# Will this change to a Trainium2 kernel pass its check?

The kernel runs 4 model parts in a row (deberta, vae, musicgen, opt350) on the 8 cores of one Trainium2 chip. It is written with Tile and Bass and kept as a source tree under src/, which a build step joins into one file. The check builds it, runs it in the instruction-level simulator with the race detector on, and compares the outputs with a reference. The source before the change passes.

## The change

~~~diff
--- a/src/deberta/attention.py
+++ b/src/deberta/attention.py
@@ -5,8 +5,8 @@
 ALU, ACT = mybir.AluOpType, mybir.ActivationFunctionType
 LOWEST = -3.0e38
 UNITS = 5 * HEADS
-EARLY = 3
-STEPS = ("score", "top", "neg", "exp", "turn_a", "turn_b", "keep_a", "keep_b", "mix", "out", "turn_out", "send")
+EARLY = 4
+STEPS = ("score", "top", "neg", "exp", "turn_a", "turn_b", "keep_a", "keep_b", "mix", "inv", "out", "turn_out", "send")
 class Attention:
     def __init__(self, k, d):
         self.k, self.d, self.nc, self.arena = k, d, k.nc, k.arena
@@ -103,13 +103,15 @@
         self.at["mix"][u] = self.pe.up(mm)
     def mixed(self, u):
         return self.scores(u)[:, TOKENS:TOKENS + 64]
+    def invert(self, u):
+        small = self.d.small
+        self.dve.after(self.act, self.at["exp"][u])
+        self.at["inv"][u] = self.dve.up(self.nc.vector.reciprocal(small[:, u, 3:4], small[:, u, 2:3]))
     def out(self, u):
         d, (h, i) = self.d, divmod(u, 5)
         inv = d.small[:, u, 3:4]
-        self.dve.after(self.act, self.at["exp"][u])
-        self.dve.up(self.nc.vector.reciprocal(inv, d.small[:, u, 2:3]))
         self.dve.after(self.pe, self.at["mix"][u])
-        self.dve.after(self.dve)
+        self.dve.after(self.dve, self.at["inv"][u])
         self.at["out"][u] = self.dve.up(self.nc.vector.tensor_scalar(d.mix[:, i, 64 * h:64 * h + 64], self.mixed(u), inv, None, ALU.mult))
     def send(self, u):
         h, i = divmod(u, 5)
@@ -136,6 +138,8 @@
             self.exp(n - 1)
         if n >= 2:
             self.turn(n - 2)
+        if live(3):
+            self.invert(n - 3)
         if live(4):
             self.out(n - 4)
         if live(2):
--- a/src/schedule.py
+++ b/src/schedule.py
@@ -42,12 +42,14 @@
     vectors = [(n, k.ins[prefix + n] if n != "time" else k.ins[prefix + n][0, :]) for n in names]
     return Params(k, layer, vectors, PARAMS + 512 * slot, k.side)
 def after_norm(k, m, e):
+    musicgen.load(k, m, "mem", "co", "up")
     edges.load(k, e)
     k.consts.load_rest(k.side)
     k.vp = params(k, "v", "vae_", VAE_VECTORS, 1)
     k.mp = params(k, "m", "musicgen_", MUSICGEN_VECTORS, 2)
     k.op = params(k, "o", "opt350_", OPT_VECTORS, 3)
 def between(k, m, o):
+    musicgen.load(k, m, "down")
     opt350.load(k, o, "k_past")
     k.consts.cast()
     for p in (k.vp, k.mp, k.op):
@@ -88,10 +90,9 @@
         deberta.project_and_mix(k, d)
         k.stream.hold(d.gotB[64:128])
         vae.load(k, e, "c2", *"kvqo")
+        musicgen.load(k, m, "ck", "cv", "q", "k", "v", "o", "cq")
         k.dp.turn(7)
         deberta.feed_forward(k, d, lambda: after_norm(k, m, e), lambda: between(k, m, o))
-        k.stream.hold(e.norms[0].got[:])
-        musicgen.load(k, m, "ck", "cv", "q", "k", "v", "o", "cq", "mem", "co", "up", "down")
         vae.run(k, e, d.y0T, beside_vae(k, d, e, m, o))
         k.stream.hold(e.rows[:])
         opt350.load(k, o, "down")
~~~

## Review

The diff splits the musicgen.load call in src/schedule.py into three earlier calls, drops the hold on e.norms[0].got that stood right before it, and splits the reciprocal from out in src/deberta/attention.py. The changed schedule comes first: which loads, holds and phases stand around the moved calls?

~~~text
$ cat -n src/schedule.py | sed -n '1,80p'
1	from contextlib import ExitStack
2	from src.common import tables
3	from src.common.arena import Arena
4	from src.common.consts import Consts
5	from src.common.map import PARAMS
6	from src.common.params import Params
7	from src.common.section import Sections
8	from src.common.stream import Stream
9	from src.common.warm import keep_warm
10	from src.deberta import ffn
11	from src.deberta import layer as deberta
12	from src.deberta import load as deberta_load
13	from src.deberta.config import VECTORS as DEBERTA_VECTORS
14	from src.deberta.plan import Plan as DebertaPlan
15	from src.musicgen import embed, mlp
16	from src.musicgen import layer as musicgen
17	from src.musicgen.config import VECTORS as MUSICGEN_VECTORS
18	from src.musicgen.plan import Plan as MusicgenPlan
19	from src.opt350 import attention as opt_attention
20	from src.opt350 import layer as opt350
21	from src.opt350.config import VECTORS as OPT_VECTORS
22	from src.opt350.plan import Plan as OptPlan
23	from src.vae import attention as vae_attention
24	from src.vae import edges
25	from src.vae import layer as vae
26	from src.vae.config import VECTORS as VAE_VECTORS
27	from src.vae.plan import Plan as VaePlan
28	class Kernel:
29	    def __init__(self, tc, ins, outs, stack):
30	        self.tc, self.nc, self.ins, self.outs = tc, tc.nc, ins, outs
31	        self.arena = Arena(tc, stack)
32	        self.consts = Consts(self.nc, self.arena, 0)
33	        self.sections = Sections(tc, self.nc)
34	        self.stream = Stream(tc, self.nc.sync, "stream", 12)
35	        self.start = Stream(tc, self.nc.scalar, "start", 2)
36	        self.side = Stream(tc, self.nc.gpsimd, "side", 4)
37	    def read_index(self):
38	        self.parity_v = self.nc.vector.partition_id() % 2
39	        self.rank_g = self.nc.gpsimd.partition_id()
40	        self.parity_g = self.rank_g % 2
41	def params(k, layer, prefix, names, slot):
42	    vectors = [(n, k.ins[prefix + n] if n != "time" else k.ins[prefix + n][0, :]) for n in names]
43	    return Params(k, layer, vectors, PARAMS + 512 * slot, k.side)
44	def after_norm(k, m, e):
45	    edges.load(k, e)
46	    k.consts.load_rest(k.side)
47	    k.vp = params(k, "v", "vae_", VAE_VECTORS, 1)
48	    k.mp = params(k, "m", "musicgen_", MUSICGEN_VECTORS, 2)
49	    k.op = params(k, "o", "opt350_", OPT_VECTORS, 3)
50	def between(k, m, o):
51	    opt350.load(k, o, "k_past")
52	    k.consts.cast()
53	    for p in (k.vp, k.mp, k.op):
54	        p.turn(7)
55	def beside_vae(k, d, e, m, o):
56	    def first():
57	        ffn.turn_back(k, d)
58	        k.stream.hold(e.norms[0].got[:])
59	        opt350.load(k, o, "v_past")
60	    def second():
61	        embed.keys_of_memory(k, m)
62	        k.stream.hold(e.norms[1].got[:])
63	        opt350.load(k, o, "q", "k", "v", "o")
64	    def fourth():
65	        k.stream.hold(e.got_v[:])
66	        opt350.load(k, o, "up")
67	    return first, second, lambda: opt_attention.turn_keys(k, o), fourth
68	def last_stores(k, m, e, only):
69	    vae_attention.store_output(k, e, only)
70	    musicgen.store_output(k, m)
71	def run(tc, ins, outs):
72	    with ExitStack() as stack:
73	        stack.enter_context(tc.manual_schedule())
74	        k = Kernel(tc, ins, outs, stack)
75	        nc = k.nc
76	        d, e, m, o = DebertaPlan(k.arena), VaePlan(k.arena), MusicgenPlan(k.arena), OptPlan(k.arena)
77	        k.read_index()
78	        k.consts.load_eye(k.start)
79	        deberta_load.first(k, d)
80	        keep_warm(k, 4, 8, k.consts.ones)
~~~

Lines 44-67 give after_norm, between and beside_vae, all on their old form; the print stops at line 80, before the moved call. MusicgenPlan is imported from src.musicgen.plan at line 18. Where does that plan place the tiles mem, co, up, down, ck, cv, q, k, v, o and cq that now load earlier?

~~~text
$ cat -n src/musicgen/plan.py | sed -n '1,60p'
1	from src.common.arena import BF, F32
2	from src.common.map import MUSICGEN_DOWN, MUSICGEN_WEIGHTS, MUSICGEN_WORK
3	from src.musicgen.config import DIM, HB, HID, KB, MB, MEM, T, TAIL
4	class Plan:
5	    def __init__(self, arena):
6	        at, o = arena.place, MUSICGEN_WEIGHTS
7	        self.w = {n: at(f"m_w_{n}", [128, KB, 128], BF, o + 2_048 * i) for i, n in enumerate(("q", "k", "v", "cq"))}
8	        o += 8_192
9	        self.w |= {n: at(f"m_w_{n}", [128, MB, 128], BF, o + 1_536 * i) for i, n in enumerate(("ck", "cv"))}
10	        o += 3_072
11	        self.w |= {n: at(f"m_w_{n}", [128, KB, DIM], BF, o + 16_384 * i) for i, n in enumerate(("o", "co"))}
12	        o += 32_768
13	        self.w["up"] = at("m_w_up", [128, KB, HID], BF, o)
14	        self.mem = at("m_mem", [128, MEM], BF, o + 8_192)
15	        self.memT = at("m_memT", [128, MB, T], BF, o + 9_728)
16	        self.ckT = at("m_ckT", [128, T], BF, o + 11_264)
17	        self.cv = at("m_cv", [128, 128], BF, o + 11_520)
18	        self.w["down"] = at("m_w_down", [128, HB, DIM], BF, MUSICGEN_DOWN)
19	        o = MUSICGEN_WORK
20	        self.x = at("m_x", [T, DIM], F32, o)
21	        self.xn = at("m_xn", [T, DIM], BF, o + 4_096)
22	        self.hT = at("m_hT", [128, KB, T], BF, o + 6_144)
23	        o += 8_192
24	        self.qT = at("m_qT", [128, T], BF, o)
25	        self.kT = at("m_kT", [128, T], BF, o + 256)
26	        self.v = at("m_v", [128, 128], BF, o + 512)
27	        self.s = at("m_s", [T, 2, T], F32, o + 768)
28	        self.p = at("m_p", [T, 2, T], BF, o + 1_792)
29	        self.pT = at("m_pT", [T, 2, T], BF, o + 2_304)
30	        self.mix = [at(f"m_mix{i}", [128, T], BF, o + 2_816 + 256 * i) for i in range(2)]
31	        self.got = [at(f"m_got{i}", [128, 8, T], BF, o + 3_328 + 2_048 * i) for i in range(2)]
32	        self.small = at("m_small", [128, 24], F32, o + 7_424)
33	        self.soft = at("m_soft", [128, 4, 2], F32, o + 7_520)
34	        o += 7_552
35	        self.hid = at("m_hid", [128, HB, T], BF, o)
36	        self.part = at("m_part", [T, DIM], BF, o + 1_024)
37	        self.tail = at("m_tail", [128, KB, TAIL], BF, o + 3_072)
38	        self.got_tail = at("m_got_tail", [128, 8, KB * TAIL], BF, o + 3_456)
39	        self.xT_tail = at("m_xT_tail", [128, KB, TAIL], F32, o + 6_528)
40	        o += 7_296
41	        self.got_rows = at("m_got_rows", [128, DIM], BF, o)
42	        self.y2_mine = at("m_y2_mine", [16, DIM], BF, MUSICGEN_WORK + 6_144)
43	        self.y2 = at("m_y2", [128, DIM], BF, MUSICGEN_WORK + 4_096)
~~~

The memory map named at src/schedule.py line 5 is src/common/map.py, and placements in the plans depend on its constants. Which constants does it define, and which offsets do they carry for the regions of the four layers?

~~~text
$ grep -rnE '^[A-Z_, ]+ = |^from src.common.map|def load|def hold|def after|def up' src
src/opt350/config.py:1:B, DIM, HID, PAST = 24, 1024, 512, 128
src/opt350/config.py:2:KB, HB = DIM // 128, HID // 128
src/opt350/config.py:3:SCALE = 0.125
src/opt350/config.py:4:VECTORS = ("b_q", "b_k", "b_v", "b_o", "g_a", "b_a", "b_up", "b_down", "g_m", "b_m")
src/opt350/config.py:5:CORES = ("core_a", "core_b", "hbm")
src/opt350/config.py:6:SPEC = {f"opt350_w_{n}": (None, CORES) for n in ("q", "k", "v", "up")}
src/opt350/tail.py:6:ALU, ACT = mybir.AluOpType, mybir.ActivationFunctionType
src/opt350/layer.py:3:def load(k, o, *names):
src/opt350/plan.py:2:from src.common.map import OPT_DOWN, OPT_TURNED, OPT_WEIGHTS, OPT_WORK
src/opt350/attention.py:5:ALU, ACT = mybir.AluOpType, mybir.ActivationFunctionType
src/deberta/config.py:1:TOKENS, DIM, HIDDEN = 1280, 768, 3072
src/deberta/config.py:2:KB = DIM // 128
src/deberta/config.py:3:HB = HIDDEN // 128
src/deberta/config.py:4:HEADS, HEAD = 3, 64
src/deberta/config.py:5:MINE = 160
src/deberta/config.py:6:HALF = 80
src/deberta/config.py:7:QUERIES = 640
src/deberta/config.py:8:WINDOW = TOKENS + 1024
src/deberta/config.py:9:VECTORS = ("b_o", "g_a", "b_a", "b_down", "g_m", "b_m", "b_up")
src/deberta/config.py:10:SPEC = {
src/deberta/plan.py:2:from src.common.map import DEBERTA_DOWN, DEBERTA_TOKENS, DEBERTA_UP, VAE_WORK
src/deberta/attention.py:5:ALU, ACT = mybir.AluOpType, mybir.ActivationFunctionType
src/deberta/attention.py:6:LOWEST = -3.0e38
src/deberta/attention.py:7:UNITS = 5 * HEADS
src/deberta/attention.py:8:EARLY = 3
src/deberta/attention.py:9:STEPS = ("score", "top", "neg", "exp", "turn_a", "turn_b", "keep_a", "keep_b", "mix", "out", "turn_out", "send")
src/deberta/ffn.py:6:ALU, ACT = mybir.AluOpType, mybir.ActivationFunctionType
src/deberta/ffn.py:7:PARTS = ((0, 3), (3, 6))
src/deberta/qkv.py:5:ALU, ACT = mybir.AluOpType, mybir.ActivationFunctionType
src/deberta/qkv.py:6:CHUNKS = ((0, 512), (512, 1024), (1024, 1280))
src/musicgen/config.py:1:T, DIM, MEM = 128, 1024, 768
src/musicgen/config.py:2:KB, MB = DIM // 128, MEM // 128
src/musicgen/config.py:3:HID = 512
src/musicgen/config.py:4:HB = HID // 128
src/musicgen/config.py:5:SCALE = 0.125
src/musicgen/config.py:6:TAIL = 24
src/musicgen/config.py:7:VECTORS = ("g_a", "b_a", "g_c", "b_c", "g_m", "b_m")
src/musicgen/config.py:8:CORES = ("core_a", "core_b", "hbm")
src/musicgen/config.py:9:SPEC = {f"musicgen_w_{n}": (None, CORES) for n in ("q", "k", "v", "cq", "ck", "cv", "up")} | {"musicgen_w_down": (CORES, None)}
src/musicgen/layer.py:3:def load(k, m, *names):
(107 lines in all)
~~~

Lines 5-18 place q, k, v and cq from MUSICGEN_WEIGHTS, then ck and cv at 8192, o and co at 11264, up at 44032, mem at 52224, and down at MUSICGEN_DOWN; the grep printed 40 of 107 lines and did not show the map constants. What are MUSICGEN_WEIGHTS, MUSICGEN_DOWN and the other region starts?

~~~text
$ cat -n src/common/map.py | sed -n '1,40p'
1	PARAMS = 5_376
2	EDGES = 7_424
3	VAE_WEIGHTS = 7_936
4	MUSICGEN_WORK = VAE_WEIGHTS
5	OPT_WORK = 33_408
6	DEBERTA_UP = VAE_WEIGHTS + 40_960
7	OPT_WEIGHTS = DEBERTA_UP
8	MUSICGEN_DOWN = OPT_WEIGHTS + 16_384
9	DEBERTA_DOWN = DEBERTA_UP + 36_864
10	VAE_WORK = DEBERTA_DOWN
11	DEBERTA_TOKENS = DEBERTA_DOWN + 36_864
12	OPT_DOWN = DEBERTA_TOKENS
13	OPT_TURNED = DEBERTA_TOKENS + 8_192
14	HOME_1 = DEBERTA_TOKENS + 18_432
15	DEBERTA_HEADS = DEBERTA_TOKENS + 30_720
16	MUSICGEN_WEIGHTS = DEBERTA_HEADS
~~~

The first read of src/schedule.py names DebertaPlan at line 14, the layer still running when the moved loads start. The map constants DEBERTA_DOWN, DEBERTA_TOKENS, DEBERTA_UP and VAE_WORK are imported at src/deberta/plan.py line 2. Which deberta tiles lie where, and which share bytes with the musicgen weights?

~~~text
$ cat -n src/deberta/plan.py | sed -n '1,60p'
1	from src.common.arena import BF, F32
2	from src.common.map import DEBERTA_DOWN, DEBERTA_TOKENS, DEBERTA_UP, VAE_WORK
3	from src.deberta.config import HALF, HB, KB, MINE, QUERIES, TOKENS, WINDOW
4	class Plan:
5	    def __init__(self, arena):
6	        at = arena.place
7	        self.w_up = [at(f"d_w_up{i}", [128, KB, 768], BF, DEBERTA_UP + 9_216 * i) for i in range(4)]
8	        self.w_down = [at(f"d_w_down{i}", [128, 6, KB * 128], BF, DEBERTA_DOWN + 9_216 * i) for i in range(4)]
9	        o = DEBERTA_TOKENS
10	        self.xT = at("d_xT", [128, KB, TOKENS], BF, o)
11	        self.x = [at(f"d_x{i}", [128, KB * 128], BF, o + 15_360 + 1_536 * i) for i in range(10)]
12	        self.s = [at(f"d_s{i}", [128, TOKENS], F32, o + 15_360 + 5_120 * i) for i in range(2)]
13	        self.p = [at(f"d_p{i}", [128, TOKENS], BF, o + 25_600 + 2_560 * i) for i in range(2)]
14	        o += 30_720
15	        self.w_qkv = [at(f"d_w_{n}", [128, KB, 192], BF, o + 2_304 * i) for i, n in enumerate("qkv")]
16	        o += 6_912
17	        self.kT = [at(f"d_kT{i}", [128, TOKENS], BF, o + 2_560 * i) for i in range(2)]
18	        o += 5_120
19	        self.qT = [at(f"d_qT{i}", [128, QUERIES], BF, o + 1_280 * i) for i in range(2)]
20	        self.v = at("d_v", [128, TOKENS // 128, 192], BF, o + 2_560)
21	        self.mix = at("d_mix", [128, 5, 192], BF, o + 6_400)
22	        o += 8_320
23	        self.win = [at(f"d_win{h}", [128, WINDOW], BF, o + 4_608 * h) for h in range(3)]
24	        o += 13_824
25	        self.pT = [at(f"d_pT{i}", [128, 10, 128], BF, o + 2_560 * i) for i in range(2)]
26	        self.xqT = at("d_xqT", [128, KB, QUERIES], BF, o)
27	        o += 7_680
28	        self.mixA = at("d_mixA", [128, 8, HALF], BF, o)
29	        self.mixB = at("d_mixB", [128, 8, HALF], BF, o + 1_280)
30	        self.gotA = at("d_gotA", [128, 8, HALF], BF, o + 2_560)
31	        self.gotB = at("d_gotB", [128, 8, HALF], BF, o + 3_840)
32	        o += 5_120
33	        self.small = at("d_small", [128, 15, 4], F32, o)
34	        self.b_rows = at("d_b_rows", [3, 192], BF, o + 256)
35	        self.b = at("d_b", [128, 6], F32, o + 640)
36	        o += 672
37	        self.w_oA = at("d_w_oA", [128, 4, KB * 128], BF, o)
38	        self.w_oB = at("d_w_oB", [128, 2, KB * 128], BF, o + 6_144)
39	        o += 9_216
40	        self.xoT = at("d_xoT", [128, KB, MINE], BF, o)
41	        self.end = o + 1_920
42	        o = DEBERTA_TOKENS
43	        self.z = at("d_z", [128, KB, MINE], F32, o)
44	        self.work = at("d_work", [128, KB, MINE], F32, o + 3_840)
45	        self.x1 = at("d_x1", [128, KB, MINE], F32, o + 7_680)
46	        self.x1b = at("d_x1b", [128, KB, MINE], BF, o + 13_440)
47	        o += 15_360
48	        self.sq = at("d_sq", [128, KB, MINE], BF, o + 10_240)
49	        self.zb = at("d_zb", [128, KB, MINE], BF, o + 12_160)
50	        self.hid = at("d_hid", [128, HB, MINE], BF, o)
51	        self.stat = at("d_stat", [128, 2, MINE], F32, DEBERTA_TOKENS + 11_520)
52	        self.y0T = at("d_y0T", [128, KB, MINE], BF, o + 8_320)
53	        self.y0 = at("d_y0", [HALF, 2, KB * 128], BF, o)
54	        self.home = at("d_home", [HALF, 8, 2, KB * 128], BF, VAE_WORK)
~~~

The map puts MUSICGEN_DOWN at 48896 + 16384 = 65280, length 8192, across d_w_up1 (58112 to 67328) and d_w_up2 (67328 to 76544); m_w_up covers 197376 to 205568, where part of d_mixB, d_gotA, d_gotB, d_small, d_b_rows, d_b and part of d_w_oA lie. Hazards: overwrite of w_up, w_oA or the head tiles, a blocked queue. Where does feed_forward call its two callbacks?

~~~text
$ cat -n src/deberta/ffn.py | sed -n '1,80p'
1	from concourse import mybir
2	from src.common import tables
3	from src.common.norm import normalize, round_and_square
4	from src.common.warm import keep_warm
5	from src.deberta.config import HALF, HB, KB, MINE
6	ALU, ACT = mybir.AluOpType, mybir.ActivationFunctionType
7	PARTS = ((0, 3), (3, 6))
8	def residual(k, s, m, bias, x, d):
9	    s.dve.after(s.pe)
10	    out = k.nc.vector.scalar_tensor_tensor(d.z[:, m, :], k.arena.bank(m)[:, 0:MINE], k.dp.col(bias, m), x[:, m, :], ALU.add, ALU.add)
11	    return round_and_square(k, s, d.z[:, m, :], d.zb[:, m, :], d.sq[:, m, :], s.dve.up(out))
12	def scaled(k, s, d, out, gain, bias, finished):
13	    for engine, (b0, b1), n in zip((s.act, s.dve), PARTS, finished):
14	        engine.after(s.dve, n)
15	        for b in range(b0, b1):
16	            g, h = k.dp.col(gain, b), k.dp.col(bias, b)
17	            if engine is s.act:
18	                engine.up(k.nc.scalar.activation(out[:, b, :], d.work[:, b, :], ACT.Identity, bias=h, scale=g))
19	            else:
20	                engine.up(k.nc.vector.tensor_scalar(out[:, b, :], d.work[:, b, :], g, h, ALU.mult, ALU.add))
21	def project_out(k, d):
22	    nc = k.nc
23	    with k.sections.open("d_out") as s:
24	        pe, dve = s.pe, s.dve
25	        slots = d.gotB[:].rearrange("p (j r) t -> p j (r t)", j=2)
26	        for m in range(KB):
27	            for g in range(4):
28	                nc.tensor.matmul(k.arena.bank(m)[:, 0:MINE], d.w_oA[:, g, 128 * m:128 * m + 128], d.gotA[:, 2 * g:2 * g + 2, :], start=g == 0, stop=False)
29	        pe.after(dve, dve.up(nc.vector.tensor_copy(slots[0:64, :, 160:320], slots[64:128, :, 0:160])))
30	        ready = []
31	        for m in range(KB):
32	            for j in range(2):
33	                mm = nc.tensor.matmul(k.arena.bank(m)[:, 0:MINE], d.w_oB[:, j, 128 * m:128 * m + 128], slots[:, j, 160:320], start=False, stop=j == 1)
34	            pe.up(mm)
35	            ready.append(residual(k, s, m, "b_o", d.xoT, d))
36	        finished = normalize(k, s, d.z, d.zb, d.work, d.sq, d.stat, (6, 7), ready, PARTS, lambda: keep_warm(k, 5, 11))
37	        scaled(k, s, d, d.x1b, "g_a", "b_a", finished)
38	        s.act.last(d.x1b)
39	        s.dve.last(d.x1b)
40	        tables.load(k, tables.GELU)
41	        for b in range(KB):
42	            dve.up(nc.vector.tensor_scalar(d.x1[:, b, :], d.work[:, b, :], k.dp.col("g_a", b), k.dp.col("b_a", b), ALU.mult, ALU.add))
43	        s.pe.last(d.gotA, d.gotB, d.w_oA, d.w_oB, d.zb, d.sq, k.arena.psum, k.consts.ones, k.consts.eye)
44	        s.pool.last(d.z, d.zb)
45	        s.act.last(d.z, d.work, d.sq, d.stat, k.dp.cols, k.consts.eps)
46	        s.dve.last(d.gotB, d.xoT, d.z, d.work, d.stat, d.x1, k.arena.psum, k.dp.cols)
47	def expand(k, d):
48	    nc = k.nc
49	    with k.sections.open("d_up") as s:
50	        at = []
51	        for m in range(HB):
52	            if m > 5:
53	                s.pe.after(s.act, at[m - 6])
54	            ps = k.arena.bank(m % 6)[:, 0:MINE]
55	            w, c = d.w_up[m // 6], 128 * (m % 6)
56	            for a in range(KB):
57	                mm = nc.tensor.matmul(ps, w[:, a, c:c + 128], d.x1b[:, a, :], start=a == 0, stop=a == KB - 1)
58	            s.act.after(s.pe, s.pe.up(mm))
59	            at.append(s.act.up(nc.scalar.activation(d.hid[:, m, :], ps, ACT.Gelu_apprx_tanh, bias=k.dp.col("b_up", m))))
60	        tables.load(k, tables.LN_EXP)
61	        s.pe.last(*d.w_up, d.x1b, k.arena.psum)
62	        s.act.last(d.hid, k.arena.psum, k.dp.cols)
63	def contract(k, d):
64	    nc = k.nc
65	    with k.sections.open("d_down") as s:
66	        ready = []
67	        for m in range(KB):
68	            for a in range(HB):
69	                mm = nc.tensor.matmul(k.arena.bank(m)[:, 0:MINE], d.w_down[a // 6][:, a % 6, 128 * m:128 * m + 128], d.hid[:, a, :], start=a == 0, stop=a == HB - 1)
70	            s.pe.up(mm)
71	            ready.append(residual(k, s, m, "b_down", d.x1, d))
72	        finished = normalize(k, s, d.z, d.zb, d.work, d.sq, d.stat, (6, 7), ready, PARTS, lambda: keep_warm(k, 5, 11))
73	        scaled(k, s, d, d.y0T, "g_m", "b_m", finished)
74	        s.pe.last(*d.w_down, d.hid, d.zb, d.sq, k.arena.psum, k.consts.ones, k.consts.eye)
75	        s.pool.last(d.z, d.zb)
76	        s.act.last(d.z, d.work, d.sq, d.stat, d.y0T, k.dp.cols, k.consts.eps)
77	        s.dve.last(d.z, d.work, d.stat, d.x1, d.y0T, k.arena.psum, k.dp.cols)
78	def turn_back(k, d):
79	    nc = k.nc
80	    with k.sections.open("d_turn_back") as s:
~~~

src/deberta/plan.py line 33 gives d_small 15 rows of 4 columns, and the diff writes column 3 earlier, in invert, while UNITS is 15. EARLY also rises to 4. What do score, top, neg, exp and turn do on each engine, and which counts do they wait on?

~~~text
$ cat -n src/deberta/attention.py | sed -n '8,87p'
8	EARLY = 3
9	STEPS = ("score", "top", "neg", "exp", "turn_a", "turn_b", "keep_a", "keep_b", "mix", "out", "turn_out", "send")
10	class Attention:
11	    def __init__(self, k, d):
12	        self.k, self.d, self.nc, self.arena = k, d, k.nc, k.arena
13	        self.at = {name: {} for name in STEPS}
14	    def enter(self, s):
15	        self.pe, self.act, self.dve, self.pool = s.pe, s.act, s.dve, s.pool
16	        self.at = {name: dict.fromkeys(steps, 0) for name, steps in self.at.items()}
17	    def scores(self, u):
18	        return self.arena.bank(3 * (u % 2), 3)
19	    def score(self, u):
20	        h, i = divmod(u, 5)
21	        p0 = 64 * (h % 2)
22	        qT, kT = self.d.qT[h // 2][p0:p0 + 64, 128 * i:128 * i + 128], self.d.kT[h // 2][p0:p0 + 64, :]
23	        if u > 1:
24	            self.pe.after(self.dve, self.at["top"][u - 2])
25	        if u > 5:
26	            self.pe.after(self.dve, self.at["out"][u - 6])
27	        for c0, c1 in ((0, 512), (512, 1024), (1024, 1280)):
28	            mm = self.nc.tensor.matmul(self.scores(u)[:, c0:c1], qT, kT[:, c0:c1], start=True, stop=True)
29	        self.at["score"][u] = self.pe.up(mm)
30	    def top(self, u):
31	        d, (h, i) = self.d, divmod(u, 5)
32	        self.dve.after(self.pe, self.at["mix"][u - 4] if u > 3 else self.at["score"][u])
33	        if u > 1:
34	            self.dve.after(self.act, self.at["exp"][u - 2])
35	        win = d.win[h][:, 1024 - 256 * i:1024 - 256 * i + TOKENS]
36	        self.at["top"][u] = self.dve.up(self.nc.vector.tensor_tensor_reduce(
37	            d.s[u % 2][:], self.scores(u)[:, 0:TOKENS], win, 1.0, LOWEST, ALU.add, ALU.max, d.small[:, u, 0:1]))
38	    def negate(self, u):
39	        small = self.d.small
40	        self.pool.after(self.dve, self.at["top"][u])
41	        self.at["neg"][u] = self.pool.up(self.nc.gpsimd.tensor_scalar(small[:, u, 1:2], small[:, u, 0:1], -1.0, None, ALU.mult))
42	    def exp(self, u):
43	        d = self.d
44	        self.act.after(self.pool, self.at["neg"][u])
45	        if u > 1:
46	            self.act.after(self.pe, self.at["turn_b"][u - 2])
47	        self.at["exp"][u] = self.act.up(self.nc.scalar.activation(
48	            d.p[u % 2][:], d.s[u % 2][:], ACT.Exp, bias=d.small[:, u, 1:2], accum_out=d.small[:, u, 2:3]))
49	    def turned(self, bank, n):
50	        return self.arena.bank_bf(bank)[:, 0:128 * n].rearrange("p (a t) -> p a t", t=128)
51	    def turn(self, u):
52	        if u < UNITS:
53	            self.pe.after(self.act, self.at["exp"][u])
54	        if u == 0:
55	            self.pe.after(self.act, max(self.at.pop(("v", 6)), self.at.pop(("v", 7))))
56	        if u > 0:
57	            self.pe.after(self.dve, max(self.at["keep_a"].get(u - 1, 0), self.at["send"].get(u - 4, 0)))
58	        if u < UNITS:
59	            self.turn_blocks(u, "turn_a", self.turned(6, EARLY), 0)
60	        if u >= 8:
61	            self.turn_out(u - 3)
62	        if u < UNITS:
63	            if u > 0:
64	                self.pe.after(self.act, self.at["keep_b"][u - 1])
65	            self.turn_blocks(u, "turn_b", self.turned(7, 10 - EARLY), EARLY)
66	    def turn_blocks(self, u, name, ps, first):
67	        for r in range(ps.shape[1]):
68	            block = self.d.p[u % 2][:, 128 * (first + r):128 * (first + r) + 128]
69	            mm = self.nc.tensor.transpose(ps[:, r, :], block, self.k.consts.eye[:])
70	        self.at[name][u] = self.pe.up(mm)
71	    def turn_out(self, u):
72	        h, i = divmod(u, 5)
73	        c0, p0 = (0, 0) if h == 1 else (128, 64)
74	        self.pe.after(self.dve, self.at["out"][u])
75	        ps = self.arena.bank_bf(6)[p0:128, 512:640]
76	        self.at["turn_out"][u] = self.pe.up(self.nc.tensor.transpose(ps, self.d.mix[:, i, c0:c0 + 128 - p0], self.k.consts.eye[:]))
77	    def values(self, i, bank):
78	        ps = self.arena.bank(bank)[:, 0:384]
79	        if ("v", bank) in self.at:
80	            self.pe.after(self.act, self.at["v", bank])
81	        for out, lhsT, rhs, start, stop in value_pairs(self.d, i, ps):
82	            mm = self.nc.tensor.matmul(out, lhsT, rhs, start=start, stop=stop)
83	        self.act.after(self.pe, self.pe.up(mm))
84	        self.at["v", bank] = self.act.up(keep_values(self.nc.scalar.copy, self.d, i, ps))
85	    def keep_a(self, u):
86	        self.dve.after(self.pe, self.at["turn_out"].get(u - 3, self.at["turn_a"][u]))
87	        if u > 1:
~~~

With EARLY 4, turn_a fills bf16 columns 0 to 512 of bank 6 and turn_out, line 75, begins at 512, so those bytes do not meet; bank 7 gets 6 blocks. Lines 21-62 of ffn.py did not show where the callbacks run. How do keep_a, keep_b, mix, send and the loop over n use EARLY and the counts?

~~~text
$ cat -n src/deberta/attention.py | sed -n '85,164p'
85	    def keep_a(self, u):
86	        self.dve.after(self.pe, self.at["turn_out"].get(u - 3, self.at["turn_a"][u]))
87	        if u > 1:
88	            self.dve.after(self.pe, self.at["mix"][u - 2])
89	        self.at["keep_a"][u] = self.dve.up(self.nc.vector.tensor_copy(self.d.pT[u % 2][:, 0:EARLY, :], self.turned(6, EARLY)))
90	    def keep_b(self, u):
91	        self.act.after(self.pe, self.at["turn_b"][u])
92	        if u > 1:
93	            self.act.after(self.pe, self.at["mix"][u - 2])
94	        self.at["keep_b"][u] = self.act.up(self.nc.scalar.copy(self.d.pT[u % 2][:, EARLY:10, :], self.turned(7, 10 - EARLY)))
95	    def mix(self, u):
96	        d, h = self.d, u // 5
97	        self.pe.after(self.dve, self.at["keep_a"][u])
98	        self.pe.after(self.act, self.at["keep_b"][u])
99	        if u > 3:
100	            self.pe.after(self.dve, self.at["out"][u - 4])
101	        for r in range(10):
102	            mm = self.nc.tensor.matmul(self.mixed(u), d.pT[u % 2][:, r, :], d.v[:, r, 64 * h:64 * h + 64], start=r == 0, stop=r == 9)
103	        self.at["mix"][u] = self.pe.up(mm)
104	    def mixed(self, u):
105	        return self.scores(u)[:, TOKENS:TOKENS + 64]
106	    def out(self, u):
107	        d, (h, i) = self.d, divmod(u, 5)
108	        inv = d.small[:, u, 3:4]
109	        self.dve.after(self.act, self.at["exp"][u])
110	        self.dve.up(self.nc.vector.reciprocal(inv, d.small[:, u, 2:3]))
111	        self.dve.after(self.pe, self.at["mix"][u])
112	        self.dve.after(self.dve)
113	        self.at["out"][u] = self.dve.up(self.nc.vector.tensor_scalar(d.mix[:, i, 64 * h:64 * h + 64], self.mixed(u), inv, None, ALU.mult))
114	    def send(self, u):
115	        h, i = divmod(u, 5)
116	        rows = slice(0, 128) if h == 1 else slice(64, 128)
117	        ps = backwards(self.arena.bank_bf(6)[rows, 512:640])
118	        to = (self.d.mixA if h == 1 else self.d.mixB)[rows]
119	        to, q = (to[:, :, 0:16], 16) if i == 0 else (to[:, 2 * i - 2:2 * i, 16:80], 64)
120	        self.dve.after(self.pe, self.at["turn_out"][u])
121	        bias = self.d.b[rows, 2:3] if h == 1 else self.d.b[rows, 5:6]
122	        self.at["send"][u] = self.dve.up(self.nc.vector.tensor_scalar(to, ps.rearrange("p (s q) -> p s q", q=q), bias, None, ALU.add))
123	    def tick(self, n):
124	        live = lambda back: 0 <= n - back < UNITS
125	        if live(-1):
126	            self.score(n + 1)
127	        if n == 0:
128	            self.values(4, 6)
129	            self.values(6, 7)
130	        if n == 1:
131	            self.values(8, 6)
132	        if live(0):
133	            self.top(n)
134	            self.negate(n)
135	        if live(1):
136	            self.exp(n - 1)
137	        if n >= 2:
138	            self.turn(n - 2)
139	        if live(4):
140	            self.out(n - 4)
141	        if live(2):
142	            self.keep_a(n - 2)
143	            self.keep_b(n - 2)
144	        if live(5) and n >= 10:
145	            self.send(n - 5)
146	        if live(3):
147	            self.mix(n - 3)
148	def attend(k, d, send_early):
149	    a, psum = Attention(k, d), k.arena.psum
150	    with k.sections.open("d_attend") as s:
151	        a.enter(s)
152	        a.score(0)
153	        for n in range(UNITS):
154	            a.tick(n)
155	        s.dve.last(d.mixA, d.mix, d.b, *d.s, *d.pT, *d.win, d.small, psum)
156	        s.act.last(*d.s, *d.p, *d.pT, d.small, psum)
157	        s.pool.last(d.small)
158	        s.pe.last(*d.qT, *d.kT, *d.p, *d.pT, d.v, d.mix, d.xT, d.w_qkv[2], k.consts.eye, psum)
159	        s.act.last(d.v)
160	    send_early()
161	    with k.sections.open("d_attend_end") as s:
162	        a.enter(s)
163	        for n in range(UNITS, UNITS + 5):
164	            a.tick(n)
~~~

ffn.py line 43 ends the PE use of d_w_oA and d_gotB in section d_out, line 61 ends w_up in d_up, and lines 21-77 hold no call of the two lambdas. What does src/deberta/layer.py do, and does it hold feed_forward?

~~~text
$ cat -n src/deberta/layer.py | sed -n '1,70p'
1	from src.common.exchange import Exchange
2	from src.deberta import attention, ffn, qkv
3	def project_and_mix(k, d):
4	    qkv.project(k, d)
5	    qkv.pick_own(k, d)
6	    mix_and_swap(k, d)
7	def feed_forward(k, d, load_tokens, load_up):
8	    ffn.project_out(k, d)
9	    load_tokens()
10	    ffn.expand(k, d)
11	    load_up()
12	    ffn.contract(k, d)
13	def mix_and_swap(k, d):
14	    outs = [(d.gotA[:], d.mixA[:]), (d.gotB[64:128], d.mixB[64:128])]
15	    with Exchange(k, [out for out, _ in outs], 2) as x:
16	        incs = []
17	        send = lambda: incs.append(x.send(len(incs), *outs[len(incs)], rearrange="R p S t -> S p R t"))
18	        attention.attend(k, d, send)
19	        send()
20	        for i in range(2):
21	            x.wait(i, incs[i], outs[i][0])
22	def home(d):
23	    return d.home[:], lambda rank: d.home[:, rank], d.y0[:]
24	def store_output(k, d, only):
25	    out, start = k.outs[0], k.nc.sync.dma_start
26	    near = out[0:256, :].rearrange("(p r t) c -> p t r c", p=2, r=8)
27	    far = out[256:1280, :].rearrange("(a p b t) c -> p b t a c", a=4, p=2, b=2)
28	    for p in range(2):
29	        start(out=near[p], in_=d.home[0:16, :, p, :], **only)
30	        for b in range(2):
31	            start(out=far[p, b], in_=d.home[16:80, b:8:2, p, :], **only)
~~~

The first print of src/schedule.py stopped at line 80, and the last hunk of the diff covers old lines 88-97. Which loads on which queue stand before and after the moved musicgen.load calls, and what do they wait behind?

~~~text
$ cat -n src/schedule.py | sed -n '76,130p'
76	        d, e, m, o = DebertaPlan(k.arena), VaePlan(k.arena), MusicgenPlan(k.arena), OptPlan(k.arena)
77	        k.read_index()
78	        k.consts.load_eye(k.start)
79	        deberta_load.first(k, d)
80	        keep_warm(k, 4, 8, k.consts.ones)
81	        tables.load(k, tables.LN_EXP)
82	        nc.gpsimd.keepalive_nop([nc.gpsimd.lower_ap(d.x[6][:])])
83	        deberta_load.second(k, d)
84	        k.stream.hold(d.win[2][:])
85	        deberta_load.third(k, d)
86	        k.dp = params(k, "d", "deberta_", DEBERTA_VECTORS, 0)
87	        vae.load(k, e, "c1")
88	        deberta.project_and_mix(k, d)
89	        k.stream.hold(d.gotB[64:128])
90	        vae.load(k, e, "c2", *"kvqo")
91	        k.dp.turn(7)
92	        deberta.feed_forward(k, d, lambda: after_norm(k, m, e), lambda: between(k, m, o))
93	        k.stream.hold(e.norms[0].got[:])
94	        musicgen.load(k, m, "ck", "cv", "q", "k", "v", "o", "cq", "mem", "co", "up", "down")
95	        vae.run(k, e, d.y0T, beside_vae(k, d, e, m, o))
96	        k.stream.hold(e.rows[:])
97	        opt350.load(k, o, "down")
98	        opt_attention.clear(k, o)
99	        only = dict(cond=nc.sync.partition_id() == 0)
100	        musicgen.run(k, m, e.rows, o.xT, [vae_attention.home(e), deberta.home(d)])
101	        k.stream.hold(m.got_rows[:])
102	        deberta.store_output(k, d, only)
103	        ride = m.y2[:], m.y2_mine[:], "R p c -> S (R p) c"
104	        opt350.run(k, o, lambda: mlp.fold_rows(k, m), ride, lambda: last_stores(k, m, e, only))
~~~

feed_forward runs project_out, after_norm, expand, between, contract (layer.py 7-12); in tick, invert(n-3) would follow exp(n-3) of step n-2, and at n 15 inv[11] resets to 0 in d_attend_end. Open: stream slots for the moved loads, d_mixA and d_mixB reads by the sends, the section border. How do Stream loads and holds wait?

~~~text
$ cat -n src/common/stream.py | sed -n '1,60p'
1	class Stream:
2	    def __init__(self, tc, engine, name, depth):
3	        self.tc, self.engine, self.name, self.turn = tc, engine, name, 0
4	        self.ring = [tc.alloc_semaphore(f"{name}_{i}") for i in range(depth)]
5	    def load(self, tensor, *pieces):
6	        sem = self.ring[self.turn % len(self.ring)]
7	        self.turn += 1
8	        with self.tc.tile_critical(name=f"{self.name}_{self.turn}", done={(sem, 16 * len(pieces)): [tensor[:]]}):
9	            for out, in_ in pieces:
10	                self.engine.dma_start(out=out, in_=in_).then_inc(sem, 16)
11	    def hold(self, tensor):
12	        self.engine.keepalive_nop([self.engine.lower_ap(tensor)])
13	    def rows(self, tensor, source):
14	        self.load(tensor, (tensor[:], source.rearrange("(a p) c -> p a c", p=128)))
~~~

The same reset at src/deberta/attention.py line 16 leaves out(11) without an explicit wait on the reciprocal of the section before it, and line 155 gives d_small to s.dve.last. Does opening or closing a section order the DVE write of column 3 with the later DVE read, and what do up, after and last do?

~~~text
$ cat -n src/common/section.py | sed -n '1,80p'
1	ENGINES = ("tensor", "scalar", "vector", "gpsimd", "sync")
2	class Steps:
3	    def __init__(self, engine, sem, done):
4	        self.engine, self.sem, self.done, self.n = engine, sem, done, 0
5	    def up(self, inst, by=1):
6	        inst.then_inc(self.sem, by)
7	        self.n += by
8	        return self.n
9	    def after(self, other, n=None):
10	        if n != 0:
11	            self.engine.wait_ge(other.sem, other.n if n is None else n)
12	    def last(self, *tensors):
13	        assert self.n, "nothing counted yet"
14	        self.done.setdefault((self.sem, self.n), []).extend(t if hasattr(t, "space") and hasattr(t, "ap") and not hasattr(t, "alloc_name") else t[:] for t in tensors)
15	class Sections:
16	    def __init__(self, tc, nc, sets=2):
17	        self.tc, self.nc, self.turn = tc, nc, 0
18	        self.sets = [{e: tc.alloc_semaphore(f"step_{e}_{i}") for e in ENGINES[:4]} for i in range(sets)]
19	        self.dma = {}
20	    def open(self, name, dma=()):
21	        sems = self.sets[self.turn % len(self.sets)]
22	        self.turn += 1
23	        for d in dma:
24	            if d not in self.dma:
25	                self.dma[d] = self.tc.alloc_semaphore(f"dma_{d}")
26	        return Section(self, name, sems, {d: self.dma[d] for d in dma})
27	class Section:
28	    def __init__(self, owner, name, sems, dma):
29	        self.done = {}
30	        self.guard = owner.tc.tile_critical(name=name, done=self.done)
31	        nc = owner.nc
32	        self.pe, self.act, self.dve, self.pool = (Steps(getattr(nc, e), sems[e], self.done) for e in ENGINES[:4])
33	        self.dma = {d: Steps(nc.sync, sem, self.done) for d, sem in dma.items()}
34	    def __enter__(self):
35	        self.guard.__enter__()
36	        return self
37	    def __exit__(self, *error):
38	        return self.guard.__exit__(*error)
~~~

section.py shows that after skips a count of 0 and that last lists tiles in the done table given to tile_critical; stream.py shows the reused semaphore ring. exchange.py was not printed, so when the sends release d_mixA and d_mixB stays open, as does how Tile applies the done tables. Does the changed kernel pass?

## Verdict

1. The change loads ck, cv, q, k, v, o, cq after the hold on d_gotB, mem, co, up after project_out, down after expand; it raises EARLY to 4 and moves the reciprocal to invert.
2. Group one covers 153344 to 180992, attention tiles of deberta/plan.py 15-23 up to the middle of d_win1, below d_mixA at 195200. The hold on received d_gotB likely follows the last send, hence mix and out.
3. mem (205568 to 207104) and up (197376 to 205568) meet d_gotA, d_gotB and d_w_oA; ffn.py 43 lists these as last used by the PE (46 lists d_gotB for the DVE), layer.py 8-9 loads afterwards. co meets d_mixA and d_mixB; the unread exchange.py leaves that release open, likely covered.
4. down (65280 to 73472) meets d_w_up1 and d_w_up2, released at ffn.py 61 before layer.py 11.
5. Bank 6: four blocks end at column 512, where turn_out begins (line 75); bank 7 holds six. keep_a and keep_b follow EARLY.
6. invert(u) runs one step before out(u) and waits on exp; out waits on inv. Most weight: inv[11] resets to 0 in d_attend_end, so out(11) has no explicit wait. Line 155 lists d.small at the final DVE count, which Tile likely awaits; open.
7. Stream has 12 slots (schedule.py 34), now reused earlier; stream.py does not show Tile's handling. Open, likely harmless. No blocking cycle was found.

Forecast: passes.

## The check

~~~text
tile_stack_deberta_vae_musicgen_opt350.py: 41 modules, 1913 lines
Relative error of output 0 in the simulator: 2.823e-03
Relative error of output 1 in the simulator: 3.691e-03
Relative error of output 2 in the simulator: 4.588e-03
Relative error of output 3 in the simulator: 9.437e-03
1 passed
~~~

## What the pass rests on

The changed kernel passed, and the check printed no reason for it, so the open points stay open. The place of mem and up after project_out is one candidate: mem lies over d_w_oA, and up over d_gotA, d_gotB and part of d_w_oA. How does arena.place release the bytes of one tile to another?

~~~text
$ cat -n src/common/arena.py | sed -n '1,60p'
1	from concourse import mybir
2	BF, F32 = mybir.dt.bfloat16, mybir.dt.float32
3	SIZE = 212_800
4	BANK = 512
5	class Arena:
6	    def __init__(self, tc, stack):
7	        self.nc = tc.nc
8	        self.base = -(-self.nc.sbuf_base // 64) * 64
9	        slack = self.base - self.nc.sbuf_base
10	        stack.enter_context(self.nc.sbuf_tensor("arena", [128, SIZE + slack], mybir.dt.uint8))
11	        self.psum = stack.enter_context(self.nc.psum_tensor("psum", [128, 8 * BANK], F32))
12	    def place(self, name, shape, dtype, offset):
13	        width = mybir.dt.size(dtype) if hasattr(mybir.dt, "size") else {BF: 2, F32: 4}[dtype]
14	        for n in shape[1:]:
15	            width *= n
16	        assert offset % 32 == 0 and 0 <= offset and offset + width <= SIZE, (name, offset, width)
17	        return self.nc.alloc_sbuf_tensor_at(name, shape, dtype, offset=self.base + offset)
18	    def bank(self, i, n=1):
19	        return self.psum[:, i * BANK:(i + n) * BANK]
20	    def bank_bf(self, i, n=1):
21	        return self.bank(i, n).bitcast(BF)
~~~

src/common/exchange.py was not printed before the verdict, which left the release of d_mixA and d_mixB open. When do the sends end their reads of these tiles, and what tells Tile so?

~~~text
$ cat -n src/common/exchange.py | sed -n '1,60p'
1	from concourse import bass, mybir
2	from concourse.libnrt import PhysicalAddress, get_dma_mask_from_physical, logical_to_physical_core_id
3	GROUPS = [list(range(8))]
4	NODES = 256
5	BY_SENDER = "R p c -> S p R c"
6	class Exchange:
7	    def __init__(self, k, outs, sems):
8	        self.k = k
9	        self.collective = k.tc.collective(replica_groups=GROUPS, shared_outs=outs, sems=sems)
10	    def __enter__(self):
11	        self.cc = self.collective.__enter__()
12	        return self
13	    def __exit__(self, *error):
14	        return self.collective.__exit__(*error)
15	    def send(self, i, out, in_, **pattern):
16	        return self.cc.remote_dma_broadcast_einops(out, in_, remote_sem=self.cc.sems[i], **pattern)
17	    def wait(self, i, inc, out, hold=False):
18	        self.cc.wait_inc(self.cc.sems[i], inc, acquire=[out], block_collective=hold)
19	    def gather(self, i, out, in_, pattern=BY_SENDER, hold=False):
20	        self.wait(i, self.send(i, out, in_, repeat=pattern), out, hold)
21	    def scatter(self, i, out, in_, pattern, **sizes):
22	        self.wait(i, self.send(i, out, in_, rearrange=pattern, sizes=sizes or None), out)
23	    def arms(self):
24	        return self.k.tc.SwitchCoreId([mybir.EngineType.Pool], n=NODES)
25	    def hand_over(self, i, out, in_):
26	        for arm in self.arms():
27	            rank = arm.logical % 8
28	            if rank < 2:
29	                there = out[64 * rank:64 * rank + 64]
30	                self.cc.remote_dma_fused([transfer(there, in_, self.cc.sems[i], **to) for to in every_core(arm)])
31	        self.cc.wait_inc(self.cc.sems[i], 2 * 2, acquire=[out])
32	    def collect(self, i, homes):
33	        for arm in self.arms():
34	            rank = arm.logical % 8
35	            for j, (_, slot, source) in enumerate(homes):
36	                self.cc.remote_dma(slot(rank), source, remote_sem=self.cc.sems[i + j], **address(arm, 0, 16))
37	            if rank == 0:
38	                for j, (buffer, _, _) in enumerate(homes):
39	                    self.cc.wait_inc(self.cc.sems[i + j], 4 * 16 + 4 * 8, acquire=[buffer])
40	def address(arm, rank, engines, taken=0):
41	    to = logical_to_physical_core_id(arm.logical - arm.logical % 8 + rank, arm.node_id_4, trn_type="TRN2")
42	    pa = PhysicalAddress.from_phys(to, node_id=arm.node_id_4)
43	    free = get_dma_mask_from_physical(arm.pa.phys, to) & ~taken
44	    mine = [e for e in range(16) if free >> e & 1][:engines]
45	    return dict(pid=pa.pnc, routing_id=pa.rid, dma_engine_mask=sum(1 << e for e in mine))
46	def transfer(out, in_, sem, pid, routing_id, dma_engine_mask):
47	    to = bass.Dst(out, rid=routing_id, pnc=pid, write_sem=sem.sem)
48	    return bass.RemoteDMATransfer(dma_engine_mask=dma_engine_mask, srcs=[in_], dsts=[to], alu_op=bass.HOSTGEN_ALU_COPY)
49	def every_core(arm):
50	    taken, keywords = 0, {}
51	    for rank in (4, 5, 6, 7, 0, 1, 2, 3):
52	        keywords[rank] = address(arm, rank, 2, taken)
53	        taken |= keywords[rank]["dma_engine_mask"]
54	    assert taken == 0xFFFF
55	    return [keywords[rank] for rank in range(8)]
~~~

section.py and stream.py hand a done table to tile_critical. Where in the library is tile_critical defined, and which lines speak of its done argument?

~~~text
$ grep -rnE 'def tile_critical|done: dict|done=|released|overlap' lib/concourse/tile.py
(library or docs, not printed)
~~~

arena.py places tiles at fixed offsets inside one arena, line 17, so no slot refuses an early overwrite; exchange.py shows the sends but no release of their sources, and the grep in lib/concourse/tile.py found no definition of tile_critical, so both stay open. Does the kernel fail when mem, co and up load before project_out?

The load of mem, co and up stands in after_norm, after project_out (layer.py 8-9). m_mem and m_w_up lie over bytes of d_w_oA, and m_w_up also over d_gotA and d_gotB. The first matmuls of d_out (ffn.py 28) read d_w_oA and d_gotA; the copy at line 29 and the matmuls at line 33 read d_gotB. With the three names moved to the load before feed_forward, program order puts the overwrite before those reads, and the fixed placement of the arena does not prevent it. The projection should then read bytes last written through m_w_up or m_mem, a bad read.

~~~diff
--- a/src/schedule.py
+++ b/src/schedule.py
@@ -42,7 +42,6 @@
     vectors = [(n, k.ins[prefix + n] if n != "time" else k.ins[prefix + n][0, :]) for n in names]
     return Params(k, layer, vectors, PARAMS + 512 * slot, k.side)
 def after_norm(k, m, e):
-    musicgen.load(k, m, "mem", "co", "up")
     edges.load(k, e)
     k.consts.load_rest(k.side)
     k.vp = params(k, "v", "vae_", VAE_VECTORS, 1)
@@ -90,7 +89,7 @@
         deberta.project_and_mix(k, d)
         k.stream.hold(d.gotB[64:128])
         vae.load(k, e, "c2", *"kvqo")
-        musicgen.load(k, m, "ck", "cv", "q", "k", "v", "o", "cq")
+        musicgen.load(k, m, "ck", "cv", "q", "k", "v", "o", "cq", "mem", "co", "up")
         k.dp.turn(7)
         deberta.feed_forward(k, d, lambda: after_norm(k, m, e), lambda: between(k, m, o))
         vae.run(k, e, d.y0T, beside_vae(k, d, e, m, o))
~~~

Bad read: the check should stop in the simulator with a message of the kind "potentially conflicting with", likely at a matmul of project_out that reads d_w_oA or d_gotA, overwritten through m_w_up or m_mem.

~~~text
tile_stack_deberta_vae_musicgen_opt350.py: 41 modules, 1912 lines
E   concourse.bass_interp.WorkerFailure: Worker process crashed during simulation: 2 (exit code 1), 3 (exit code 1), 4 (exit code 1), 5 (exit code 1), 6 (exit code 1), 7 (exit code 1), 8 (exit code 1)
E   Worker 2 raised RuntimeError: Attempt to read data for sbuf tensor timed_kernel/d_gotB_143 (id: 54) accessed memory that's potentially conflicting with
E     - timed_kernel/m_w_up_222 (debug: Some(OpDebugInfo(OpDebugInfoData { op_name: None, tensorizer_id: None, filename: Some("tile_stack_deberta_vae_musicgen_opt350.py"), lineno: Some(59), bass_funcname: Some("common_arena__Arena.place"), kernel_name: Some("test_tile_stack_deberta_vae_musicgen_opt350:timed_kernel"), 
E    [len(self.mem_ids) = 206]
E   caused by RuntimeError: in instruction I-1584: OpDebugInfo(OpDebugInfoData { op_name: None, tensorizer_id: None, filename: Some("tile_stack_deberta_vae_musicgen_opt350.py"), lineno: Some(496), bass_funcname: Some("deberta_ffn__project_out"), kernel_name: Some("test_tile_stack_deberta_vae_musicgen_opt350:timed_kernel"), 
E   (The other workers' errors are in this exception's `raised`, and on stderr.)
1 failed
~~~

## Why

By src/common/map.py and the two plan.py files, m_w_up shares arena bytes with d_gotA, d_gotB and part of d_w_oA. The change loads mem, co and up in after_norm, which feed_forward calls after project_out, where those three deberta tiles are read; this version passed. With the three loads moved ahead of feed_forward, worker 2 stopped in project_out on a read of d_gotB that the message calls potentially conflicting with m_w_up. The three names moved together, so mem and co are not isolated, nor are EARLY, invert, the dropped hold and the other moved loads, alike in both runs.

The try's forecast held in kind but named d_w_oA or d_gotA, while the printed message names d_gotB.

In these runs, loading mem, co and up after project_out held, and loading them before it failed.

Read before the verdict: src/schedule.py:1-80, src/musicgen/plan.py:1-60, src/common/map.py:1-40, src/deberta/plan.py:1-60, src/deberta/ffn.py:1-80, src/deberta/attention.py:8-87, src/deberta/attention.py:85-164, src/deberta/layer.py:1-70, src/schedule.py:76-130, src/common/stream.py:1-60, src/common/section.py:1-80.
